# Will this change to a Trainium2 kernel pass its check?

The kernel runs 3 model parts in a row (t5enc, olmod, granited) on the 8 cores of one Trainium2 chip. It is written with Tile and Bass and kept as a source tree under src/, which a build step joins into one file. The check builds it, runs it in the instruction-level simulator with the race detector on, and compares the outputs with a reference. The source before the change passes.

## The change

~~~diff
--- a/src/olmod/mlp.py
+++ b/src/olmod/mlp.py
@@ -61,4 +61,5 @@
             square, scale = pack_half(k, n, ps, k.gains[:, 1, :], k.d_mine)
             pipe.signal(square, "sum_packed" if n else "squared")
             pipe.signal(scale, "sum_packed" if n else "scaled")
+    return pipe.section
 
--- a/src/olmod/stages.py
+++ b/src/olmod/stages.py
@@ -90,10 +90,11 @@
     ex.settle(k.ss_mine, k.a_mine, k.b_mine, k.z_mine)
     warm_pe(k, WARM_Z, k.zeros, ring="tp")
     k.d_mine = k.sb("d_mine", [B, ROW], F32)
-    sum_partials(k)
+    packed = sum_partials(k)
     n = B // 2
     place = lambda rank, half: halves(k.d_all, n, 64 * (rank // 4))(half)[:, rank % 4, :]
     ex.gather_pairs(k.d_all, halves(k.d_mine, n), place, rows=n)
     ex.close()
     second_residual(k)
+    return packed
 
--- a/src/schedule.py
+++ b/src/schedule.py
@@ -34,7 +34,6 @@
     granited.prepare(gran)
     gran.loads.take(START)
     olmod.feed_forward(olmo)
-    gran.loads.take(FIRST - START)
     olmo_to_granite(olmo, gran)
     granited.run(gran)
 def encoder_to_olmo(enc, olmo):
@@ -60,7 +59,8 @@
     olmo.loads.until("v")
     olmo.loads.take(8)
 def olmo_to_granite(olmo, gran):
-    olmod.finish(olmo)
+    packed = olmod.finish(olmo)
+    gran.loads.take(FIRST - START, behind=packed)
     granited.open_layers(gran)
     halves_to_rows(gran.nc, gran.rows, olmo.res, BATCH)
     olmod_output.store(olmo, olmo.nc.scalar)
~~~

## Review

The diff moves gran.loads.take(FIRST - START) in src/schedule.py from after olmod.feed_forward to after olmod.finish, with a new argument behind=packed. This look opens src/schedule.py to find where START and FIRST come from, and which calls surround the moved take.

~~~text
$ cat -n src/schedule.py | sed -n '1,80p'
1	from src.common.consts import build_shared
2	from src.common.handover import columns_to_rows, halves_to_rows
3	from src.common.program import Layer, Program
4	from src.granited import inputs as granited_inputs
5	from src.granited import plan as granited_plan
6	from src.granited import stages as granited
7	from src.granited.config import BATCH, FIRST, START
8	from src.olmod import consts as olmod_consts
9	from src.olmod import inputs as olmod_inputs
10	from src.olmod import output as olmod_output
11	from src.olmod import plan as olmod_plan
12	from src.olmod import stages as olmod
13	from src.t5enc import inputs as t5enc_inputs
14	from src.t5enc import output as t5enc_output
15	from src.t5enc import plan as t5enc_plan
16	from src.t5enc import stages as t5enc
17	from src.t5enc.config import DOWN_PARTS
18	def run(tc, stack, ins, outs):
19	    program = Program(tc, stack)
20	    enc = Layer(program, "t5enc", t5enc_plan.PLACES, t5enc_plan.BANKS, ins, outs[0])
21	    olmo = Layer(program, "olmod", olmod_plan.PLACES, olmod_plan.BANKS, ins, outs[1])
22	    gran = Layer(program, "granited", granited_plan.PLACES, granited_plan.BANKS, ins, outs[2])
23	    enc.loads, olmo.loads, gran.loads = t5enc_inputs.load_list(enc), olmod_inputs.load_list(olmo), granited_inputs.load_list(gran)
24	    stack.enter_context(tc.manual_schedule())
25	    build_shared(program)
26	    t5enc.start(enc)
27	    t5enc.open_attention(enc)
28	    t5enc.attend(enc)
29	    t5enc.feed_forward(enc)
30	    encoder_to_olmo(enc, olmo)
31	    olmod.project(olmo)
32	    olmo.loads.until("mlp")
33	    olmod.attend(olmo)
34	    granited.prepare(gran)
35	    gran.loads.take(START)
36	    olmod.feed_forward(olmo)
37	    gran.loads.take(FIRST - START)
38	    olmo_to_granite(olmo, gran)
39	    granited.run(gran)
40	def encoder_to_olmo(enc, olmo):
41	    olmod.alloc_landing(olmo)
42	    t5enc_output.open_outputs(enc, [olmo.xn])
43	    for n in range(len(DOWN_PARTS)):
44	        t5enc_output.down_part(enc, n)
45	        if n == 0:
46	            columns_to_rows(enc.exchange, olmo.xn, enc.yown[0])
47	        t5enc_output.send_output(enc, n)
48	        if n == 1:
49	            olmod_inputs.load_rows(olmo)
50	            olmod_consts.build_constants(olmo)
51	        if n == 2:
52	            olmo.loads.take(behind=enc.down_done[n])
53	            olmod_consts.build_attention_constants(olmo)
54	        if n == 4:
55	            olmo.loads.take(6, behind=enc.down_done[n])
56	    enc.nc.scalar.preload_act_table_set("natural_log_exp_and_others")
57	    enc.exchange.close()
58	    olmod.open_layer(olmo)
59	    t5enc_output.store_outputs(enc, enc.nc.sync)
60	    olmo.loads.until("v")
61	    olmo.loads.take(8)
62	def olmo_to_granite(olmo, gran):
63	    olmod.finish(olmo)
64	    granited.open_layers(gran)
65	    halves_to_rows(gran.nc, gran.rows, olmo.res, BATCH)
66	    olmod_output.store(olmo, olmo.nc.scalar)
~~~

Line 37 of src/schedule.py takes FIRST - START loads before olmo_to_granite; START and FIRST are imported from src.granited.config at line 7, and gran.loads comes from granited_inputs.load_list at line 23. This look follows line 23: which tiles does the granited load list fill, and in which order?

~~~text
$ cat -n src/granited/inputs.py | sed -n '1,60p'
1	from src.common.stream import Load, LoadList, by_chunk, by_partition
2	from src.common.types import BF16, OWN, P
3	from src.granited.config import BATCH, BATCHES, E, HID, KCH, LAYERS, ROWS
4	def load_list(k):
5	    k.w, units = {}, []
6	    for l in range(LAYERS):
7	        names = [(_wq, l), (_wkv, l)] if l else [(_kc, 0), (_wkv, 0), (_wq, 0)]
8	        names += [(_vc, l), (_wo, l), *((_wgu, l, half, which) for half in range(2) for which in range(2))]
9	        names += [(_kc, l + 1)] if l + 1 < LAYERS else []
10	        units += names + [(_wd, l, a) for a in range(2)]
11	    units = [(f"layer {args[0]}", lambda unit=unit, args=args: unit(k, *args)) for unit, *args in units]
12	    return LoadList(k.stream, k.name, units, batches=BATCHES)
13	def _tile(k, key, place, shape, slot=0):
14	    if key not in k.w:
15	        k.w[key] = k.sb(place, [P, *shape], BF16, slot=slot)
16	    return k.w[key]
17	def _rows(k, name, l):
18	    return by_partition(k.ins[name][l], KCH)
19	def _wq(k, l):
20	    return [Load(_tile(k, ("wq", l), "wq", [KCH, 256], l), _rows(k, "w_q", l))]
21	def _wkv(k, l):
22	    return [Load(_tile(k, (name, l), name, [KCH, E]), _rows(k, "w_" + name[1], l)) for name in ("wk", "wv")]
23	def _kc(k, l):
24	    return [Load(_tile(k, ("kc", l), "kc", [64 * E], l), k.ins["k_past"][l].rearrange("b o (q s) e -> (b o q) (s e)", q=4))]
25	def _vc(k, l):
26	    src = k.ins["v_past"][l].rearrange("(b1 b2) o (p c) e -> (b2 o p) b1 (c e)", b2=2, c=4)
27	    return [Load(_tile(k, ("vc", l), "vc", [16, 4 * E]), src)]
28	def _wo(k, l):
29	    return [Load(_tile(k, ("wo", l), "wo", [KCH, OWN], l), by_chunk(k.ins["w_o"][l]))]
30	def _wgu(k, l, half, which):
31	    t = _tile(k, ("wgu", l, half), "wgu", [2, KCH // 2, HID], 2 * (l % 2) + half)
32	    rows = slice(half * KCH // 2, (half + 1) * KCH // 2)
33	    return [Load(t, _rows(k, ("w_gate", "w_up")[which], l)[:, rows, :], part=t[:, which])]
34	def _wd(k, l, a):
35	    t = _tile(k, ("wd", l, a), "wd", [KCH, OWN], 2 * (l % 2) + a)
36	    return [Load(t, k.ins["w_down"][l].rearrange("(a p c) n -> a p c n", a=2, c=KCH)[a])]
37	def load_small(k):
38	    k.rows = k.sb("rows", [ROWS, KCH * P], BF16)
39	    k.angles = k.sb("angles", [1, 2, 32], BF16)
40	    loads = [Load(k.angles, k.ins[name][:, :], part=k.angles[:, i, :]) for i, name in enumerate(("cos", "sin"))]
41	    for i, name in enumerate(("g_a", "g_m")):
42	        first = BATCH + LAYERS * i
43	        loads.append(Load(k.rows, k.ins[name][:, :], part=k.rows[first : first + LAYERS, :]))
44	    k.stream.small("granited_rows", loads, k.nc.scalar)
~~~

For layer 0, the granited list runs kc, wkv, wq, vc, wo, four wgu units, kc of layer 1, then two wd units, each allocated through k.sb by place name. This look follows src/common/stream.py, imported at line 1: how does take treat its count and the behind argument, and what does batches do?

~~~text
$ cat -n src/common/stream.py | sed -n '1,80p'
1	from dataclasses import dataclass
2	from typing import Any
3	from src.common.order import after
4	from src.common.types import P
5	LANES = 10
6	KIB = 1024
7	@dataclass
8	class Load:
9	    tile: Any
10	    src: Any
11	    part: Any = None
12	    piece: int | None = None
13	    tracked: bool = False
14	class Stream:
15	    def __init__(self, tc):
16	        self.tc, self.nc = tc, tc.nc
17	        self.lanes = [tc.alloc_semaphore(f"lane_{k}") for k in range(LANES)]
18	        self.count = 0
19	        self.last = {}
20	        self.groups = 0
21	    def _start(self, load, queue, **kw):
22	        kw |= {} if load.piece is None else {"max_dma_last_dim": load.piece}
23	        return queue.dma_start(out=load.tile[:] if load.part is None else load.part, in_=load.src, **kw)
24	    def issue(self, name, loads, behind=None):
25	        run, loads = [], list(loads)
26	        for load in loads:
27	            if not load.tracked:
28	                run.append(load)
29	                continue
30	            behind = self._section(name, run, behind)
31	            run, dma = [], self._start(load, self.nc.sync)
32	            if behind is not None:
33	                behind = after(self.tc, dma, behind, f"{name} held back")
34	        self._section(name, run, behind)
35	    def _section(self, name, run, behind):
36	        if not run:
37	            return behind
38	        done, seen = {}, {}
39	        with self.tc.tile_critical(name=f"load_{name}_{self.count}", done=done) as section:
40	            for load in run:
41	                lane = self.count % LANES
42	                sem = self.lanes[lane]
43	                self.count += 1
44	                if lane in seen:
45	                    self.nc.sync.wait_ge(sem, seen[lane])
46	                seen[lane] = seen.get(lane, 0) + 16
47	                self._start(load, self.nc.sync).then_inc(sem, 16)
48	                done[(sem, seen[lane])] = [load.tile]
49	                self.last[lane] = load.tile
50	        if behind is not None:
51	            after(self.tc, section, behind, f"{name} held back")
52	        return None
53	    def small(self, name, loads, queue):
54	        sem = self.tc.alloc_semaphore(f"small_{name}")
55	        tiles = list({id(x.tile): x.tile for x in loads}.values())
56	        with self.tc.tile_critical(name=f"small_{name}", done={(sem, 16 * len(loads)): tiles}):
57	            for load in loads:
58	                self._start(load, queue).then_inc(sem, 16)
59	class LoadList:
60	    def __init__(self, stream, layer, units, piece=None, batches=()):
61	        self.stream, self.layer, self.units, self.piece = stream, layer, list(units), piece
62	        self.batches = iter(batches)
63	    def take(self, n=1, behind=None):
64	        loads = []
65	        for name, unit in self.units[:n]:
66	            loads += unit()
67	        del self.units[:n]
68	        for load in loads:
69	            load.piece = load.piece or self.piece
70	        if loads:
71	            self.stream.issue(f"{self.layer}_{name}", loads, behind)
72	    def until(self, name, behind=None):
73	        self.take([unit for unit, _ in self.units].index(name), behind)
74	    def batch(self, behind):
75	        self.take(next(self.batches), behind)
76	def by_chunk(w):
77	    return w.rearrange("(c p) n -> p c n", p=P)
78	def by_partition(w, chunks):
79	    return w.rearrange("(p c) n -> p c n", c=chunks)
80	def by_core(w, chunks):
~~~

Line 45 of src/common/stream.py makes nc.sync wait on a lane reused inside a section, and lines 50-51 order the section after behind. Places pass through k.sb. From PLACES at lines 21-22 of src/schedule.py: where are the granited and olmod places, FIRST, START and BATCHES set?

~~~text
$ grep -rnE 'PLACES|FIRST|START\b|BATCHES|def sb\b|def after|class Pipe|\.section\b|loads\.(take|until|batch)|def signal' src
src/olmod/stages.py:49:            k.loads.take()
src/olmod/stages.py:53:    k.loads.take(3)
src/olmod/stages.py:60:    k.loads.take()
src/olmod/plan.py:10:PLACES = {
src/olmod/plan.py:27:PLACES |= pack(
src/olmod/plan.py:30:PLACES |= pack(
src/olmod/plan.py:37:PLACES |= pack(
src/schedule.py:7:from src.granited.config import BATCH, FIRST, START
src/schedule.py:20:    enc = Layer(program, "t5enc", t5enc_plan.PLACES, t5enc_plan.BANKS, ins, outs[0])
src/schedule.py:21:    olmo = Layer(program, "olmod", olmod_plan.PLACES, olmod_plan.BANKS, ins, outs[1])
src/schedule.py:22:    gran = Layer(program, "granited", granited_plan.PLACES, granited_plan.BANKS, ins, outs[2])
src/schedule.py:32:    olmo.loads.until("mlp")
src/schedule.py:35:    gran.loads.take(START)
src/schedule.py:37:    gran.loads.take(FIRST - START)
src/schedule.py:52:            olmo.loads.take(behind=enc.down_done[n])
src/schedule.py:55:            olmo.loads.take(6, behind=enc.down_done[n])
src/schedule.py:60:    olmo.loads.until("v")
src/schedule.py:61:    olmo.loads.take(8)
src/common/arena.py:49:    def sb(self, arena, name, shape, dtype, slot=None, skip=0):
src/common/order.py:4:def after(tc, later, earlier, why, wait=True):
src/common/program.py:24:    def sb(self, name, shape, dtype, slot=None, skip=0):
src/common/pipeline.py:2:class Pipeline:
src/common/pipeline.py:6:        self.section = None
src/common/pipeline.py:10:        self.section = self.stack.enter_context(guard)
src/common/pipeline.py:17:    def signal(self, instruction, what):
src/granited/stages.py:49:        k.loads.batch(last)
src/granited/stages.py:55:        k.loads.batch(last)
src/granited/config.py:11:START, FIRST = 4, 12
src/granited/config.py:12:BATCHES = (2, 3, 3, 3, 2, 3, 3, 2, 0, 0, 0, 0)
src/granited/inputs.py:3:from src.granited.config import BATCH, BATCHES, E, HID, KCH, LAYERS, ROWS
src/granited/inputs.py:12:    return LoadList(k.stream, k.name, units, batches=BATCHES)
src/granited/mlp.py:33:    k.loads.batch(k.nc.tensor.transpose(ht[:], hid[:], k.const["ident"][:]))
src/granited/plan.py:4:PLACES = {
src/granited/plan.py:17:PLACES |= pack([(N.at, O.end)], {"mg": (1024, 2), "xm": (1024, 2), "hg": (2048, 2), "xa": (1024, 2), "out": 4096})
src/granited/plan.py:18:PLACES |= pack(
src/granited/plan.py:26:PLACES |= pack(
src/granited/oproj.py:11:    k.loads.batch(turned)
src/t5enc/stages.py:17:    k.loads.until("ffn")
src/t5enc/stages.py:25:    k.loads.take()
src/t5enc/stages.py:75:    k.loads.take(behind=k.nc.gpsimd.tensor_copy(probe[:], k.mixall[0][:, 1, CORES - 1, 0:1]))
(46 lines in all)
~~~

Line 11 of src/granited/config.py sets START 4 and FIRST 12, so the moved take covers units 5 to 12 of src/granited/inputs.py lines 7-10: wo, four wgu, kc of layer 1, two wd. From the PLACES hit in src/granited/plan.py: at which offsets do wo, wgu, kc and wd lie?

~~~text
$ cat -n src/granited/plan.py | sed -n '1,50p'
1	from src.common.arena import pack, place, places
2	from src.common.spans import A, B, C, D, E, F, G, H, I, J, K, L, M, N, O, Q, S
3	from src.granited.config import BATCH, KT_PITCH
4	PLACES = {
5	    "kc": places(8192, K.at, I.at),
6	    "wq": places(8192, K.at + 8192, D.at),
7	    "wo": places(8192, K.at + 16384, B.at + 8192),
8	    "wk": place(G.at, 2048),
9	    "wv": place(G.at + 2048, 2048),
10	    "vc": place(G.at + 4096, 8192),
11	    "wkv": place(M.at + 8192, 4096),
12	    "rows": place(M.at + 8192, 4096),
13	    "wgu": places(16384, L.at, F.at, A.at, A.at + 16384),
14	    "wd": places(8192, F.at + 16384, M.at, C.at, C.at + 8192),
15	}
16	assert A.end == B.at
17	PLACES |= pack([(N.at, O.end)], {"mg": (1024, 2), "xm": (1024, 2), "hg": (2048, 2), "xa": (1024, 2), "out": 4096})
18	PLACES |= pack(
19	    [Q.whole, (B.at + 16384, B.end)],
20	    {
21	        "kt": 2 * BATCH * KT_PITCH, "rot_q0": 256, "rot_q1": 256, "rot_k": 256, "mask": 64, "ones_d": 256, "eps": 32, "angles": 128,
22	        "keep": 256, "swap": 256, "cos_sin": 32, "rot_full": 256, "rep_m": 256, "gains": 192, "xt_in": 1024, "x_own": 512,
23	        "angles_wide": 512, "gain_g_a": 1024,
24	    },
25	)
26	PLACES |= pack(
27	    [J.whole, S.whole, E.whole, H.whole],
28	    {
29	        "ptx": 4352, "gain_g_m": 1024, "xr": (256, 2), "qx": 2112, "xg": 1024, "qkv": 192, "vrep": 256, "p": 512, "vxp": 256,
30	        "mixn": 128, "hz": 512, "th": 512, "zu": 512, "hid": 256, "last": 128, "mix_send": (256, 2), "x_send": (128, 2),
31	        "h_send": (256, 2), "fin": 512, "diag": (128, 2), "dsum": (32, 2), "hi": (64, 2), "lo": (64, 2), "root": (128, 2),
32	        "rstd": (128, 2), "bias": (32, 2), "sums": (32, 2), "pn": (32, 2), "tot": (32, 2), "rinv": (32, 2), "pr": (32, 2), "hr": (32, 2),
33	    },
34	)
35	BANKS = {
36	    "s": (0,),
37	    "kt": (2, 3),
38	    "mm": (4, 5, 6),
39	    "small": (7,),
40	}
~~~

The list of PLACES hits also points to src/olmod/plan.py lines 10-37, the olmod side of the same arena. Which olmod tiles lie at which offsets, and is any of them, such as d_mine or d_all from src/olmod/stages.py in the diff, in the granited areas?

~~~text
$ cat -n src/olmod/plan.py | sed -n '1,60p'
1	from src.common.arena import pack, place, places
2	from src.common.spans import A, B, C, D, E, F, G, H, I, J, K, L, M, N, O, Q, S
3	from src.olmod.config import NG
4	PAGE = 4096
5	def _pages(span):
6	    return [span.at + PAGE * g for g in range(span.size // PAGE)]
7	_KEYS = _pages(L) + _pages(D) + _pages(F)
8	_VALUES = _pages(G)[:1] + _pages(B) + _pages(G)[1:] + _pages(K)[:4]
9	assert len(_KEYS) == len(_VALUES) == NG
10	PLACES = {
11	    "wqkv": place(K.at, 8192, 3),
12	    "k": places(PAGE, *_KEYS),
13	    "v": places(PAGE, *_VALUES),
14	    "kt": place(A.at, PAGE, 6),
15	    "wo": place(I.at, 8192),
16	    "z_mine": place(I.at + PAGE, PAGE),
17	    "gate": places(8192, _KEYS[0], _KEYS[4], _KEYS[8], K.at + 16384),
18	    "up": places(8192, _KEYS[2], _KEYS[6], _KEYS[10], M.at),
19	    "down": place(A.at, 8192, 3),
20	    "down_f": place(_VALUES[1], PAGE),
21	    "down_q": place(_VALUES[2], 2048, 2),
22	    "x1n": place(_VALUES[3], PAGE),
23	    "res": place(_VALUES[4], 2048),
24	    "sg": place(_VALUES[5], PAGE),
25	    "xn": place(J.at, PAGE),
26	}
27	PLACES |= pack(
28	    [C.whole], {"ss_all": 384, "a_all": 4096, "b_all": 4160, "z_all": 4096, "d_all": 2080, "a_mine": 512, "b_mine": 544, "ss_m": 32}
29	)
30	PLACES |= pack(
31	    [(J.at + PAGE, J.end), Q.whole, H.whole],
32	    {
33	        "zeros": 1024, "ident_f": 512, "ones_f": 512, "row_b": 1536, "row_g": 1024, "kt_new": 3072, "v_new": 3072,
34	        "mask_b": 1280, "qm": 768, "rot": 512, "perm_f": 384, "perm": 192, "mask_a": 64, "eps": 32, "cols": 32,
35	    },
36	)
37	PLACES |= pack(
38	    [O.whole, N.whole, E.whole, S.whole],
39	    {
40	        "xt": 1536, "sq": 384, "ss_mine": 384, "qkg": 768, "qk_rot": 768, "vn": 512, "r_qk": 384, "qt": 192, "mx": 32, "m": 32,
41	        "nb": 32, "sums": 32, "den": 32, "diag_den": 384, "rden": 384, "mixt": 192, "e": 4352, "et": 3264, "mt_all": 1536,
42	        "x1t": 1536, "d_mine": 544, "ss_a": 32, "r_a": 32, "diag": 96, "ss_parts": 32, "hid": (1024, 2), "hidt": (384, 2),
43	        "junk": (256, 2), "gains": 1024,
44	    },
45	)
46	BANKS = {
47	    "tp": (7, 5, 6),
48	    "b": (0, 1, 2, 3, 4),
49	}
~~~

By plan lines, the moved loads land at K plus 16384 (wo), L and F (wgu), I (kc), F plus 16384 and M (wd); olmod lists gate at K plus 16384, up at M, and wo with z_mine at I. From the diff's finish hunk: when are z_mine and d_mine made and used in src/olmod/stages.py?

~~~text
$ cat -n src/olmod/stages.py | sed -n '40,119p'
40	    kt = {}
41	    for g in range(NG):
42	        kt[g] = keys_transpose(k, g)
43	        if g == 2:
44	            open_scores(k)
45	        if g == NT - 1:
46	            finish_qk(k)
47	            project_v(k)
48	        if g % NT == NT - 1:
49	            k.loads.take()
50	        if g % NT == 0 and g:
51	            scores(k, g // NT - 1, kt)
52	    scores(k, NR - 1, kt)
53	    k.loads.take(3)
54	    softmax(k)
55	    transpose_weights(k)
56	    for g in range(NG):
57	        weighted_values(k, g)
58	        if g == 3:
59	            denominators(k)
60	    k.loads.take()
61	    mix_to_rows(k)
62	    k.exchange.gather(k.a_all[:], k.a_mine[:])
63	def feed_forward(k):
64	    ex = k.exchange
65	    build_gains(k)
66	    warm_pe(k, WARM_A, k.zeros, ring="tp")
67	    output_projection(k)
68	    ex.gather(k.b_all[:], k.b_mine[:])
69	    residual_on_pe(k)
70	    warm_pe(k, WARM_B, k.zeros, ring="tp")
71	    warm_pe(k, WARM_X, k.zeros, k.b_all[:].bitcast(BF16)[:, 0, :8], ring="tp")
72	    first_residual(k)
73	    k.nc.scalar.preload_act_table_set("silu_and_others")
74	    gate_up(k, 0, range(DC))
75	    silu_product(k, 0)
76	    gate_up(k, 1, range(DC // 2))
77	    transpose_hidden(k, 0)
78	    gate_up(k, 1, range(DC // 2, DC))
79	    silu_product(k, 1)
80	    k.nc.scalar.preload_act_table_set("natural_log_exp_and_others")
81	    down(k, range(3))
82	    transpose_hidden(k, 1)
83	    down(k, range(3, FH))
84	    k.z_mine = k.sb("z_mine", [B, CORES * NL], BF16)
85	    finish_down(k)
86	def finish(k):
87	    ex = k.exchange
88	    ex.scatter(k.z_all[:], k.z_mine[:])
89	    first_residual_rows(k)
90	    ex.settle(k.ss_mine, k.a_mine, k.b_mine, k.z_mine)
91	    warm_pe(k, WARM_Z, k.zeros, ring="tp")
92	    k.d_mine = k.sb("d_mine", [B, ROW], F32)
93	    sum_partials(k)
94	    n = B // 2
95	    place = lambda rank, half: halves(k.d_all, n, 64 * (rank // 4))(half)[:, rank % 4, :]
96	    ex.gather_pairs(k.d_all, halves(k.d_mine, n), place, rows=n)
97	    ex.close()
98	    second_residual(k)
~~~

The other hunk of the diff adds return pipe.section at the end of sum_partials in src/olmod/mlp.py. What does that function run inside the pipeline section, which engines does it use, and which gate, up and down tiles do the earlier lines read?

~~~text
$ cat -n src/olmod/mlp.py | sed -n '1,64p'
1	from src.common.activation import gated
2	from src.common.matmul import side_by_side
3	from src.common.pipeline import Pipeline
4	from src.common.transpose import columns, copier, transposes
5	from src.common.types import ACT, BF16, CORES, F32, P
6	from src.olmod.config import B, DC, FH, HC
7	from src.olmod.rows import column_halves, pack_half
8	def gate_up(k, half, chunks):
9	    if half == chunks[0] == 0:
10	        k.ps_gu = [k.ps("b", [P, HC], F32) for _ in range(2)]
11	    cols = slice(HC * half, HC * (half + 1))
12	    accs = [k.ps_gu[half][row : row + B, :] for row in (0, 64)]
13	    steps = [[(k.x1t[:, c, :], w[c][:, cols]) for w in (k.wg, k.wu)] for c in chunks]
14	    side_by_side(k.nc, accs, steps, start=chunks[0] == 0, stop=chunks[-1] == DC - 1)
15	def silu_product(k, half):
16	    ps = k.ps_gu[half]
17	    gated(k.nc, k.hid[half][:], ps[:B, :], ps[64 : 64 + B, :], ACT.Silu, [k.sg[:, half, :]])
18	def transpose_hidden(k, half):
19	    tp = k.ps("tp", [P, FH, B], BF16)
20	    transposes(k.nc, tp, columns(k.hid[half], FH), k.const["ident"])
21	    copier(k.nc, 1 - half)[1](k.hidt[half][:], tp[:])
22	def down_block(k, half, f, q):
23	    accs = [k.ps_z[n][q][64 * n : 64 * n + B, :] for n in range(2)]
24	    step = [(k.hidt[half][:, f, :], k.wd[half][f][n][q]) for n in range(2)]
25	    return side_by_side(k.nc, accs, [step], start=half == f == 0, stop=half == 1 and f == FH - 1)
26	def down(k, blocks):
27	    if blocks[0] == 0:
28	        k.ps_z = [[k.ps("b", [P, 512], F32) for q in range(2)] for n in range(2)]
29	    for f in blocks:
30	        for q in range(2):
31	            down_block(k, 0, f, q)
32	def finish_down(k):
33	    with Pipeline(k, "finish_down") as pipe:
34	        pipe.done("summed", k.hidt[1], *k.wd_tiles[1])
35	        pipe.done("packed", k.z_mine, *k.ps_z[0], *k.ps_z[1])
36	        for f in range(FH):
37	            for q in range(2):
38	                last = down_block(k, 1, f, q)
39	                if f == FH - 1:
40	                    pipe.signal(last, "summed")
41	        for n in range(2):
42	            engine, copy = copier(k.nc, n)
43	            for q in range(2):
44	                pipe.wait(engine, "summed", q + 1)
45	                at = 1024 * n + 512 * q
46	                pipe.signal(copy(k.z_mine[:, at : at + 512], k.ps_z[n][q][64 * n : 64 * n + B, :]), "packed")
47	def sum_partials(k):
48	    nc = k.nc
49	    tiles, ps = column_halves(k)
50	    with Pipeline(k, "sum_partials") as pipe:
51	        pipe.done("added", k.z_all, k.const["ident"])
52	        pipe.done("sum_packed", k.d_mine, k.gains, *k.junk, *tiles)
53	        parts = [[(k.const["ident"][:B, :B], k.z_all[:, r, P * n : P * (n + 1)]) for n in range(2)] for r in range(CORES)]
54	        pipe.signal(side_by_side(nc, ps, parts), "added")
55	        pipe.wait(nc.scalar, "added")
56	        pipe.wait(nc.vector, "added")
57	        for n in range(2):
58	            if n:
59	                pipe.wait(nc.scalar, "scaled")
60	                pipe.wait(nc.vector, "squared")
61	            square, scale = pack_half(k, n, ps, k.gains[:, 1, :], k.d_mine)
62	            pipe.signal(square, "sum_packed" if n else "squared")
63	            pipe.signal(scale, "sum_packed" if n else "scaled")
~~~

The grep placed class Pipeline, with section set to None at line 6 and entered at line 10, in src/common/pipeline.py. What object does pipe.section hold after the function has left its context, and how do its signals order the engines inside it?

~~~text
$ cat -n src/common/pipeline.py | sed -n '1,50p'
1	from contextlib import ExitStack
2	class Pipeline:
3	    def __init__(self, k, name):
4	        self.k, self.name = k, name
5	        self.counts, self.tiles, self.table = {}, {}, {}
6	        self.section = None
7	    def __enter__(self):
8	        self.stack = ExitStack()
9	        guard = self.k.tc.tile_critical(name=f"{self.k.name}_{self.name}", done=self.table)
10	        self.section = self.stack.enter_context(guard)
11	        return self
12	    def __exit__(self, kind, value, trace):
13	        if kind is None:
14	            for what, count in self.counts.items():
15	                self.table[(self.k.sem(what), count)] = self.tiles.get(what, [])
16	        return self.stack.__exit__(kind, value, trace)
17	    def signal(self, instruction, what):
18	        instruction.then_inc(self.k.sem(what), 1)
19	        self.counts[what] = self.counts.get(what, 0) + 1
20	        return self.counts[what]
21	    def wait(self, engine, what, count=None):
22	        engine.wait_ge(self.k.sem(what), self.counts[what] if count is None else count)
23	    def done(self, what, *tiles):
24	        self.tiles.setdefault(what, []).extend(tiles)
~~~

Pipeline lines 9-10 keep the object entered from tile_critical in section, and it stays set after exit; sum_partials' section holds engine work on PE, scalar and vector (lines 54-63 of src/olmod/mlp.py). The grep showed def after at line 4 of src/common/order.py: what edge or wait does it make between two sections?

~~~text
$ cat -n src/common/order.py | sed -n '1,40p'
1	from concourse import mybir
2	def _ins(x):
3	    return x if isinstance(x, mybir.Instruction) else x.ins
4	def after(tc, later, earlier, why, wait=True):
5	    kind = mybir.DependencyClass.Sync if wait else mybir.DependencyClass.NoSync
6	    info = mybir.DependencyInfo(kind, mybir.DependencyReason.DATA)
7	    tc.add_manual_dep(_ins(later), _ins(earlier).name, info, reason=why)
8	def no_dep(tc, later, earlier, why):
9	    tc.declare_no_dep(_ins(later), _ins(earlier).name, reason=why)
~~~

z_mine at I plus 4096 and kc of layer 1 at I share bytes, and the old take ran before ex.scatter at line 88 of src/olmod/stages.py. The grep gave def sb at line 49 of src/common/arena.py: what waits does the arena set when a tile is placed over a live one?

~~~text
$ cat -n src/common/arena.py | sed -n '1,80p'
1	import math
2	from dataclasses import dataclass
3	import concourse.bass as bass
4	from src.common.spans import SHARED
5	from src.common.types import P, size_of
6	BANK_BYTES = 2048
7	BANKS = 8
8	@dataclass(frozen=True)
9	class Place:
10	    slots: tuple
11	    size: int
12	def place(at, size, slots=1):
13	    return Place(tuple(at + i * size for i in range(slots)), size)
14	def places(size, *at):
15	    return Place(at, size)
16	def pack(spans, sizes):
17	    spans, out = [list(s) for s in spans], {}
18	    for name, size in sizes.items():
19	        size, slots = size if isinstance(size, tuple) else (size, 1)
20	        size = -(-size // 32) * 32
21	        span = next((s for s in spans if s[1] - s[0] >= size * slots), None)
22	        assert span, f"no room for {name} ({size} x {slots}): {spans}"
23	        out[name] = place(span[0], size, slots)
24	        span[0] += size * slots
25	    return out
26	class Arena:
27	    def __init__(self, tc, stack):
28	        self.sbuf = stack.enter_context(tc.tile_pool(name="arena", bufs=1))
29	        self.psum = stack.enter_context(tc.tile_pool(name="banks", bufs=1, space=bass.MemoryType.PSUM))
30	        self.made = 0
31	    def _label(self, name):
32	        self.made += 1
33	        return f"{name}_{self.made}"
34	    def sbuf_tile(self, name, shape, dtype, at):
35	        label = self._label(name)
36	        return self.sbuf.tile(shape, dtype, name=label, tag=label, offset=at)
37	    def psum_tile(self, name, shape, dtype, bank):
38	        label = self._label(name)
39	        return self.psum.tile(shape, dtype, name=label, tag=label, offset=bank * BANK_BYTES)
40	class Plan:
41	    def __init__(self, prefix, places, banks):
42	        self.prefix, self.places, self.banks, self.turn = prefix, places, banks, {}
43	        for name, p in places.items():
44	            assert all(at % 32 == 0 and 0 <= at and at + p.size <= SHARED.at for at in p.slots), (prefix, name, p)
45	    def take(self, kind, name, slot, n):
46	        if slot is None:
47	            slot = self.turn[kind, name] = (self.turn.get((kind, name), -1) + 1) % n
48	        return slot % n
49	    def sb(self, arena, name, shape, dtype, slot=None, skip=0):
50	        where = self.places[name]
51	        size = math.prod(shape[1:]) * size_of(dtype)
52	        assert shape[0] <= P and skip + size <= where.size, f"{self.prefix}.{name}: {skip} + {size} bytes in {where}"
53	        at = where.slots[self.take("sb", name, slot, len(where.slots))] + skip
54	        return arena.sbuf_tile(f"{self.prefix}_{name}", shape, dtype, at)
55	    def ps(self, arena, name, shape, dtype, slot=None):
56	        ring = self.banks[name]
57	        size = math.prod(shape[1:]) * size_of(dtype)
58	        bank = ring[self.take("ps", name, slot, len(ring))]
59	        assert bank * BANK_BYTES + size <= BANKS * BANK_BYTES, f"{self.prefix}.{name}: bank {bank} + {size} bytes"
60	        return arena.psum_tile(f"{self.prefix}_ps_{name}", shape, dtype, bank)
~~~

Arena lines 34-36 pass overlapping tiles to the Tile pool with an offset and set no wait; order.py lines 5-7 add a Sync dependency by instruction name. From pipe.section and the semaphore names in sum_partials: does other code reuse those semaphores, does down_done also hold a section, and which code puts work on nc.sync?

~~~text
$ grep -rnE 'down_done|"squared"|"scaled"|"sum_packed"|"added"|def sem\b|alloc_semaphore|nc\.sync|def (settle|scatter|gather_pairs|close)\b|pipe\.section' src
src/olmod/mlp.py:51:        pipe.done("added", k.z_all, k.const["ident"])
src/olmod/mlp.py:52:        pipe.done("sum_packed", k.d_mine, k.gains, *k.junk, *tiles)
src/olmod/mlp.py:54:        pipe.signal(side_by_side(nc, ps, parts), "added")
src/olmod/mlp.py:55:        pipe.wait(nc.scalar, "added")
src/olmod/mlp.py:56:        pipe.wait(nc.vector, "added")
src/olmod/mlp.py:59:                pipe.wait(nc.scalar, "scaled")
src/olmod/mlp.py:60:                pipe.wait(nc.vector, "squared")
src/olmod/mlp.py:62:            pipe.signal(square, "sum_packed" if n else "squared")
src/olmod/mlp.py:63:            pipe.signal(scale, "sum_packed" if n else "scaled")
src/schedule.py:52:            olmo.loads.take(behind=enc.down_done[n])
src/schedule.py:55:            olmo.loads.take(6, behind=enc.down_done[n])
src/schedule.py:59:    t5enc_output.store_outputs(enc, enc.nc.sync)
src/common/stream.py:17:        self.lanes = [tc.alloc_semaphore(f"lane_{k}") for k in range(LANES)]
src/common/stream.py:31:            run, dma = [], self._start(load, self.nc.sync)
src/common/stream.py:45:                    self.nc.sync.wait_ge(sem, seen[lane])
src/common/stream.py:47:                self._start(load, self.nc.sync).then_inc(sem, 16)
src/common/stream.py:54:        sem = self.tc.alloc_semaphore(f"small_{name}")
src/common/exchange.py:24:    def close(self):
src/common/exchange.py:34:    def scatter(self, every, mine, pattern=SCATTER):
src/common/exchange.py:45:    def gather_pairs(self, every, source, target, rows=32):
src/common/exchange.py:61:    def settle(self, *sources):
src/common/program.py:12:    def sem(self, name):
src/common/program.py:14:            self.sems[name] = self.tc.alloc_semaphore(name)
src/common/program.py:28:    def sem(self, name):
src/granited/residual.py:47:    nc.sync.dma_start(out=k.out[:, :], in_=every[:])
src/t5enc/output.py:7:    k.yown, k.down_done = [], []
src/t5enc/output.py:39:    k.down_done.append(pipe.section)
~~~

The grep showed that src/t5enc/output.py line 39 also appends pipe.section to down_done, that "squared", "scaled" and "sum_packed" occur in src/olmod/mlp.py alone, and that nc.sync gets loads, the encoder store and a granited output. The rules of tile_critical and the bodies in src/common/exchange.py were not read. With that left open, does the changed kernel pass?

## Verdict

1. The change moves the load of units 5 to 12 (START 4, FIRST 12) from before olmod.finish to after it, behind the sum_partials section.
2. Memory: granited kc of layer 1 at I (src/granited/plan.py line 5) covers z_mine at I plus 4096 (src/olmod/plan.py line 16). Before, that tile was made between z_mine's creation and its scatter and settle (src/olmod/stages.py lines 84-90). Now it comes after both, so program order agrees with lifetime. The arena sets no wait itself; the Tile pool likely does. Likewise gate, up and wo at L, F, M, K and I were made before finish. d_mine and d_all lie in other spans.
3. Semaphores: "squared", "scaled" and "sum_packed" appear in src/olmod/mlp.py alone, so no other named section raises them. How Tile lowers a dependency on a section was not read; down_done holds the same kind of section at src/t5enc/output.py line 39. That remains open, with low weight.
4. Order: the loads depend on sum_partials, which precedes them, and finish cannot need loads emitted later. The grep shows no explicit nc.sync in olmod. The exchange bodies were not read, so its queues stay open; work in finish now stands ahead of the loads rather than behind them.
5. The heaviest risk is step 3, a wait on a reused section semaphore. It likely comes out safe.

Forecast: passes.

## The check

~~~text
tile_stack_t5enc_olmod_granited.py: 49 modules, 2239 lines
Relative error of output 0 in the simulator: 3.908e-03
Relative error of output 1 in the simulator: 6.253e-03
Relative error of output 2 in the simulator: 7.145e-03
1 passed
~~~

## What the pass rests on

The check passed, with output errors of 3.908e-03, 6.253e-03 and 7.145e-03. The kc load of layer 1 overlaps z_mine at I plus 4096, so the settle at line 90 of src/olmod/stages.py may be what guards it. Following the defs found in src/common/exchange.py: what do scatter, gather_pairs, settle and close order?

~~~text
$ cat -n src/common/exchange.py | sed -n '1,75p'
1	import concourse.bass as bass
2	from src.common.peers import FAR_ENGINES, peers_of, rank_of
3	from src.common.types import CORES, ENG, GROUPS
4	SLOTS = "R p f -> S p R f"
5	STACK = "R p f -> S (R p) f"
6	SCATTER = "R p (S f) -> S p R f"
7	RING = 48
8	def halves(t, n, first=0):
9	    return lambda half: t[first + n * half : first + n * (half + 1)]
10	class Exchange:
11	    def __init__(self, tc):
12	        self.tc = tc
13	        self.cc = self.guard = None
14	        self.used = 0
15	        self.opened = 0
16	    def open(self, landing, sends, stream=None):
17	        assert self.cc is None
18	        sems = sends if self.opened else RING
19	        self.guard = self.tc.collective(replica_groups=GROUPS, shared_outs=[t[:] for t in landing], sems=sems, stream=stream)
20	        self.cc = self.guard.__enter__()
21	        self.used, self.opened = 0, self.opened + 1
22	    def ready(self, landing):
23	        self.cc.wait_entry_barrier(synchronizes=[t[:] for t in landing])
24	    def close(self):
25	        self.guard.__exit__(None, None, None)
26	        self.cc = self.guard = None
27	    def _sem(self):
28	        self.used += 1
29	        return self.cc.sems[self.used - 1]
30	    def gather(self, every, mine, pattern=SLOTS):
31	        sem = self._sem()
32	        inc = self.cc.remote_dma_broadcast_einops(every, mine, remote_sem=sem, repeat=pattern)
33	        self.cc.wait_inc(sem, inc, acquire=[every])
34	    def scatter(self, every, mine, pattern=SCATTER):
35	        sem = self._sem()
36	        inc = self.cc.remote_dma_broadcast_einops(every, mine, remote_sem=sem, rearrange=pattern)
37	        self.cc.wait_inc(sem, inc, acquire=[every])
38	    def _send(self, arm, sem, targets, rows):
39	        transfers = []
40	        for pa, engine, source, target in targets:
41	            to = bass.Dst(target, rid=pa.rid, pnc=pa.pnc, write_sem=sem.sem)
42	            form = bass.DmaForm("packet", rows=rows)
43	            transfers.append(bass.RemoteDMATransfer(dma_engine_mask=1 << engine, pieces=[([bass.Src(source)], [to])], forms=[form]))
44	        self.cc.remote_dma_fused(transfers)
45	    def gather_pairs(self, every, source, target, rows=32):
46	        sem = self._sem()
47	        for arm in self.tc.SwitchCoreId([ENG.Pool], n=128):
48	            mine = rank_of(arm)
49	            sends = [(pa, e, source(h), target(mine, h)) for pa, engines in peers_of(arm) for h, e in enumerate(engines)]
50	            self._send(arm, sem, sends, rows)
51	        self.cc.wait_inc(sem, 2 * CORES, acquire=[every[:]])
52	    def to_rank0(self, every, mine):
53	        sem, rows = self._sem(), mine.shape[0] // len(FAR_ENGINES)
54	        for arm in self.tc.SwitchCoreId([ENG.Pool], n=128):
55	            if rank_of(arm) == 0:
56	                self.cc.wait_inc(sem, len(FAR_ENGINES) * (CORES - 1), acquire=[every[:]])
57	                continue
58	            pa, _ = next(iter(peers_of(arm)))
59	            cuts = [(e, slice(rows * i, rows * (i + 1))) for i, e in enumerate(FAR_ENGINES)]
60	            self._send(arm, sem, [(pa, e, mine[cut, :], every[cut, rank_of(arm), :]) for e, cut in cuts], rows)
61	    def settle(self, *sources):
62	        for t in sources:
63	            self.tc.nc.gpsimd.memset(t[0:1, 0:1], 0.0)
~~~

Lines 61-63 of src/common/exchange.py settle each source by a gpsimd memset of one element, and lines 34-37 send z_mine and wait on arrivals into z_all. From cc.wait_inc and remote_dma_broadcast_einops on those lines: where in lib/concourse/tile.py does the library define their waits?

~~~text
$ grep -rnE 'def (wait_inc|remote_dma\w*|collective|_\w*remote\w*|tile_critical|add_manual_dep|declare_no_dep)|local_sem|acquire|source buffer|in flight' lib/concourse/tile.py
(library or docs, not printed)
~~~

The grep pointed to lines 629-652 of lib/concourse/tile.py for the rules on local_sem and acquire_for_writing, and to 727 and 952 for wait_inc and the broadcast. This look reads the first of these: when may a core overwrite the source of a send, such as z_mine, that names no local_sem?

~~~text
$ cat -n lib/concourse/tile.py | sed -n '624,700p'
(library or docs, not printed)
~~~

The grep also pointed to the broadcast at line 952 of lib/concourse/tile.py, whose text near 977 speaks of a load that waits on a send. On what does a later writer's wait for the send rest when no local_sem is named?

~~~text
$ cat -n lib/concourse/tile.py | sed -n '952,1022p'
(library or docs, not printed)
~~~

By lines 632-636 of lib/concourse/tile.py, a send that names no local_sem is given one of Tile's own DMA-complete semaphores, so the settle is likely not the sole guard of z_mine. The moved load's readers rest on the done entry at line 48 of src/common/stream.py. What does the library say of a tile that a critical section's done does not name?

~~~text
$ grep -rnE '``done``|``done=|done: .*(dict|Mapping)|in ``done|no ``done|not in ``?done|done\b.*\b(section|critical|tiles)\b|def declare_no_dep' lib/concourse
(library or docs, not printed)
~~~

The lib/concourse grep found the done argument only in tile_rust.pyi line 854 and did not say what an unnamed tile does, so the patch keeps every tile named but under one lane. The moved section holds 8 loads: wo 1, wgu 4, kc 1, wd 2 (src/granited/inputs.py lines 8-10). Do the readers' waits rest on the right lane?

The moved loads now start only after sum_partials, closer to granited.run, which likely reads wo, wgu, kc and wd soon. Line 48 of src/common/stream.py names each tile under the lane its own transfer increments, so a reader waits for that arrival. The patch names the six tiles of the moved section's eight loads under its first lane, that of wo, and leaves the other lanes with empty lists. A reader of wgu, kc or wd should then wait for wo alone, with nothing ordering it after the transfer it needs, and the run should fail with a race on a weight tile.

~~~diff
--- a/src/common/stream.py
+++ b/src/common/stream.py
@@ -45,7 +45,8 @@
                     self.nc.sync.wait_ge(sem, seen[lane])
                 seen[lane] = seen.get(lane, 0) + 16
                 self._start(load, self.nc.sync).then_inc(sem, 16)
-                done[(sem, seen[lane])] = [load.tile]
+                late = "granited" in name and len(run) == 8
+                done[(sem, seen[lane])] = [load.tile] if not late else [x.tile for x in run] if load is run[0] else []
                 self.last[lane] = load.tile
         if behind is not None:
             after(self.tc, section, behind, f"{name} held back")
~~~

Data race: the race detector should report RaceCondition between a load into granited wgu, kc or wd and its reader. Less likely, a read meets old olmod bytes first and the message says potentially conflicting with.

~~~text
tile_stack_t5enc_olmod_granited.py: 49 modules, 2240 lines
E   concourse.bass_interp.WorkerRaceCondition: Worker process crashed during simulation: 1 (exit code 1), 2 (exit code 1), 3 (exit code 1), 4 (exit code 1), 5 (exit code 1), 6 (exit code 1), 7 (exit code 1), 8 (exit code 1)
E   Worker 1 raised bass_rust.RaceCondition: Single-core race (core 0)
E   READ(granited_wgu_585_4970) without proper synchronization with prior op WRITE(granited_wgu_585_4970) that updates lane_5 to 128, but this READ only waited on lane_5 >= 112. The prior op is SDMA packets on HWDGE queue of SP (qSPDynamicHW) engines 0,1,2,3,4,5,6,7,8,9,10,11,12,13,14,15 (#90 on engine 0).
E   Prior Instruction I-4978 :  SP DMACopy wait:S[lane_5]>=112 out=[dt.bfloat16@granited_wgu_585_4970_set:[[8192, 128], [1, 4096]]] in=[dt.bfloat16@granited_w_gate_set:[[8192, 128], [1, 4096]]] queue=qSPDynamicHW mode=Copy oob_is_err=True cce_op=AluOpType.bypass single_packet=False ant_dge_precooked=True  update:S[lane_5]+=16 layer=timed_kernel
E   Current Instruction I-5710 :  PE Matmult out=[dt.float32@granited_ps_mm_656_5709_set:[[256, 32], [1, 256]]] in=[dt.bfloat16@granited_wgu_585_4970_set:[[8192, 128], [4096, 2], [4, 128]], dt.bfloat16@granited_xg_651_5699_set:[[512, 128], [1, 32]]] start_tensor_calc=True stop_tensor_calc=False tile_size=(128, 32) tile_position=(0, 0) ldweights=False  layer=timed_kernel
E   Prior WRITE AP: PhysicalAccessPattern(ap=[[8192, 128], [1, 4096]], offset=0, dtype=dt.bfloat16, dynamic_ap_info=None, memref='granited_wgu_585_4970', memsetref='granited_wgu_585_4970_set', shape_register=None, bass_ap=None)
E   Current READ AP: PhysicalAccessPattern(ap=[[8192, 128], [4096, 2], [4, 128]], offset=0, dtype=dt.bfloat16, dynamic_ap_info=None, memref='granited_wgu_585_4970', memsetref='granited_wgu_585_4970_set', shape_register=None, bass_ap=None)
E   Shadow view of prior WRITE:3173
E   Shadow view of current READ:3778
E   Prior Instruction Traceback:
E     File "test_sim_stack_t5enc_olmod_granited.py", line 1161, in test_tile_stack_t5enc_olmod_granited
E       _rtest()
E     File "test_sim_stack_t5enc_olmod_granited.py", line 867, in test_tile_stack_t5enc_olmod_granited
E       _ret = tile_stack_t5enc_olmod_granited_kernel(tc, ins, outs)
E     File "src/main.py:11, in tile_stack_t5enc_olmod_granited_kernel
E       schedule__run(tc, stack, ins, outs)
E     File "src/schedule.py:37, in schedule__run
E       schedule__olmo_to_granite(olmo, gran)
E     File "src/schedule.py:63, in schedule__olmo_to_granite
E       gran.loads.take(granited_config__FIRST - granited_config__START, behind=packed)
E     File "src/common/stream.py:72, in take
E       self.stream.issue(f"{self.layer}_{name}", loads, behind)
E     File "src/common/stream.py:34, in issue
E       self._section(name, run, behind)
E     File "src/common/stream.py:47, in _section
E       self._start(load, self.nc.sync).then_inc(sem, 16)
E     File "src/common/stream.py:23, in _start
E       return queue.dma_start(out=load.tile[:] if load.part is None else load.part, in_=load.src, **kw)
E   Current Instruction Traceback:
E     File "test_sim_stack_t5enc_olmod_granited.py", line 1161, in test_tile_stack_t5enc_olmod_granited
E       _rtest()
E     File "test_sim_stack_t5enc_olmod_granited.py", line 867, in test_tile_stack_t5enc_olmod_granited
E       _ret = tile_stack_t5enc_olmod_granited_kernel(tc, ins, outs)
E     File "src/main.py:11, in tile_stack_t5enc_olmod_granited_kernel
E       schedule__run(tc, stack, ins, outs)
E     File "src/schedule.py:38, in schedule__run
E       granited_stages__run(gran)
E     File "src/granited/stages.py:51, in granited_stages__run
E       granited_mlp__gather_hidden(k, granited_mlp__hidden(k, xm, gain, [w["wgu", l, half] for half in range(2)]), hg)
E     File "src/granited/mlp.py:18, in granited_mlp__hidden
...
E     File "src/common/matmul.py:11, in common_matmul__side_by_side
E       last = nc.tensor.matmul(acc, a, b, start=start and i == 0, stop=stop and i == len(operands) - 1, **kw)
E   caused by RuntimeError: in instruction I-5710: OpDebugInfo(OpDebugInfoData { op_name: None, tensorizer_id: None, filename: Some("tile_stack_t5enc_olmod_granited.py"), lineno: Some(550), bass_funcname: Some("common_matmul__side_by_side"), kernel_name: Some("test_tile_stack_t5enc_olmod_granited:timed_kernel"), 
E   (The other workers' errors are in this exception's `raised`, and on stderr.)
1 failed
~~~

## Why

The changed kernel passed with the late take in src/schedule.py, made after olmod.finish and behind the sum_partials section. In program order, kc of layer 1 then follows the settle of z_mine, whose bytes it shares; the runs do not isolate whether that order, or the `behind` edge, matters. The last run changed only line 48 of src/common/stream.py: the six tiles of the eight moved loads stood under the first load's lane and count. Worker 1 reported a RaceCondition: a PE Matmult read granited_wgu having waited only for lane_5 >= 112, while the SP load of that tile raised lane_5 to 128. In these runs, the section of these eight loads held with each load's tile named under that load's own lane and count, and raced with all six tiles under the first load's.

Read before the verdict: src/schedule.py:1-80, src/granited/inputs.py:1-60, src/common/stream.py:1-80, src/granited/plan.py:1-50, src/olmod/plan.py:1-60, src/olmod/stages.py:40-119, src/olmod/mlp.py:1-64, src/common/pipeline.py:1-50, src/common/order.py:1-40, src/common/arena.py:1-80.
